# Will this change to a Trainium2 kernel pass its check?

The kernel runs 3 model parts in a row (retnet, hunyuan, clip) on the 8 cores of one Trainium2 chip. It is written with Tile and Bass and kept as a source tree under src/, which a build step joins into one file. The check builds it, runs it in the instruction-level simulator with the race detector on, and compares the outputs with a reference. The source before the change passes.

## The change

~~~diff
--- a/src/hunyuan/layer.py
+++ b/src/hunyuan/layer.py
@@ -77,11 +77,12 @@
     exchanged_tiles(L)
 def project(L):
     L.heads_block = open_block(L, [L.m2, L.xown, L.Kall, L.Vall, *L.mixg], "mod2 xown keys values mix0 mix1")
-    for tt in range(NT):
-        L.before.store(tt)
     L.wm2, plan_m2 = plan_wmod(L, "w_mod2", 22 * 128, 11 * 128)
     L.wo, plan_o = plan_square(L, "w_o", rows="(p t) n -> p t n")
-    L.stream.prefetch("text", [plan_m2, plan_text(L), plan_late_vectors(L) + plan_o])
+    L.stream.prefetch("text", [plan_m2, plan_text(L), plan_late_vectors(L)])
+    for tt in range(4, NT):
+        L.before.store(tt)
+    L.stream.prefetch("w_o", [plan_o])
     text_tiles(L)
     run(L, ORDER_QKV, STEPS)
 def attention(L):
--- a/src/retnet/layer.py
+++ b/src/retnet/layer.py
@@ -19,7 +19,7 @@
     "rope": rope, "V": evac_v, "G": evac_g, "s": scores, "fade": fade_scores, "pv": values,
     "ln": norm_stats, "gate": norm_gate, "M": send_mix, "T": turn_mix, "m": share_mix, "o": out_proj, "r": residual,
     "O": chain(out_proj, residual), "X": send_x1, "U": chain(second_rms, up_proj, gelu),
-    "t": turn_hid, "D": down_part, "S": finish,
+    "t": turn_hid, "D": down_part, "S": finish, "store": lambda L, b: L.handover.store(b),
 }
 def start(L):
     start_tiles(L)
--- a/src/schedule.py
+++ b/src/schedule.py
@@ -4,8 +4,9 @@
 from src.hunyuan.plan import modulation_tiles
 from src.retnet import layer as retnet
 BETWEEN = """
-h:begin0 r:U2 h:zero0 r:D1 h:vec0 r:t2 r:S0 r:U3 h:cond0 h:zero1 r:D2 r:t3 r:S1 h:zero2 r:U4 h:mod0
-h:stats0 r:D3 h:apply0 r:t4 r:S2 h:stats1 r:U5 h:tables0 h:finish0 r:D4 h:apply1 r:t5 r:S3 h:stats2 r:D5
+h:begin0 r:U2 h:zero0 r:D1 h:vec0 r:t2 r:S0 r:store0 r:U3 h:cond0 h:zero1 r:D2 r:t3 r:S1 r:store1 h:zero2
+r:U4 h:mod0 h:stats0 r:D3 h:apply0 r:t4 r:S2 r:store2 h:stats1 r:U5 h:tables0 h:finish0 r:D4 h:apply1
+r:t5 r:S3 r:store3 h:stats2 r:D5
 """
 LAST_ROWS = "h:turn0 r:S4 h:bias0 h:qkv0 h:apply2 r:S5 h:norm0 h:stats3 h:apply3"
 def first_layer(R, H):
~~~

## Review

The diff moves calls of before.store from the project step of src/hunyuan/layer.py into the schedule as r:store0 to r:store3, through L.handover.store. Where are handover, before and store defined and used in src/?

~~~text
$ grep -rnE 'handover|before|def store|\.store\(' src
src/retnet/layer.py:2:from src.common.handover import Handover
src/retnet/layer.py:51:def open_handover(L, names, also):
src/retnet/layer.py:53:    L.handover = Handover(L, "handover.first", NB, CW)
src/retnet/layer.py:54:    L.handover.open([f"rows{b}" for b in range(NB)] + names, also)
src/retnet/layer.py:58:    L.handover.all_sent()
src/retnet/start.py:138:        self.empty(lambda n: dve, before=lambda n: n == at["own", NB - 1] and dve.wait_ge(self.sem["sq"], squares),
src/retnet/ffn.py:58:    L.handover.send(b, y, slice(0, CW), f"rows{b}")
src/hunyuan/layer.py:2:from src.common.handover import Handover
src/hunyuan/layer.py:58:    "mod": lambda L, _: modulate(L, L.wm01, [slice(t, D, KT) for t in range(KT)], L.before.block, L.m01, "mod01"),
src/hunyuan/layer.py:72:def take_rows(L, handover, y):
src/hunyuan/layer.py:73:    L.x, L.y, L.before = [handover.rows(tt, D) for tt in range(NT)], y, handover
src/hunyuan/layer.py:81:        L.before.store(tt)
src/hunyuan/layer.py:124:    L.handover = Handover(L, "handover.second", NT, SL)
src/hunyuan/layer.py:125:    L.down_block = L.handover.open([f"{n}{tt}" for n in ("recv", "rows") for tt in range(NT)], also=L.recv)
src/hunyuan/layer.py:135:    L.handover.all_sent()
src/hunyuan/ffn.py:81:    L.handover.send(tt, o[:], slice(0, SL), f"rows{tt}")
src/schedule.py:17:    retnet.open_handover(R, ["mod01"], [H.m01])
src/schedule.py:18:    hunyuan.take_rows(H, R.handover, R.y)
src/schedule.py:35:    clip.both_layers(C, hunyuan.down(H), H.handover)
src/common/handover.py:19:    def store(self, b):
src/common/handover.py:23:    def stores(self):
src/common/handover.py:26:            self.store(b)
src/common/relay.py:24:    def empty(self, engine_of, before=lambda n: None, after=lambda n: None):
src/common/relay.py:27:            before(n + 1)
src/common/memory.py:22:188256  24576  handover.first        retnet.down       hunyuan.qkv
src/common/memory.py:23:113632  16896  handover.second       hunyuan.down      clip.start
src/clip/layer.py:67:def both_layers(L, before, handover):
src/clip/layer.py:68:    L.rows = handover.rows
src/clip/layer.py:70:    first = [("before", before), ("stores", handover.stores()), ("rows", normalise_rows(L)), ("open", open_up(L))]
src/clip/attention.py:120:    for before, pair in zip(PAIRS, PAIRS[1:]):
src/clip/attention.py:122:        yield from mix(L, ch, l, before, s, made[before])
~~~

The grep placed the class in src/common/handover.py, with store at line 19; it is built at src/retnet/layer.py:53 and opened at line 54. What does store wait for, which queue does it use, and which tile does it read?

~~~text
$ cat -n src/common/handover.py | sed -n '1,60p'
1	from src.common.exchange import open_block
2	from src.common.names import BF, CORES, P
3	from src.common.planner import Cost
4	from src.common.tiles import rows
5	class Handover:
6	    def __init__(self, L, area, tiles, cols):
7	        self.L, self.sources = L, []
8	        self.landed = [L.take(area, f"rows{b}", [P, CORES, cols], BF) for b in range(tiles)]
9	    def open(self, names, also=()):
10	        self.block = open_block(self.L, [*also, *self.landed], [*names, "sent"])
11	        return self.block
12	    def send(self, b, src, cols, name):
13	        self.block.share(self.landed[b][:, :, cols], src, name, sent="sent")
14	        self.sources.append(src)
15	    def all_sent(self):
16	        self.block.all_sent("sent", len(self.sources), self.sources)
17	    def rows(self, b, n):
18	        return rows(self.landed[b][:])[:, 0:n]
19	    def store(self, b):
20	        sp = self.L.nc.sync
21	        out = self.L.out[b * P:(b + 1) * P, :].rearrange("t (c d) -> t c d", c=CORES)
22	        sp.dma_start(out=out, in_=self.landed[b][:], cond=self.L.m.index(sp) == 0)
23	    def stores(self):
24	        for b, _ in enumerate(self.landed):
25	            yield Cost(("dma", 0.1), needs=[("landed", b)])
26	            self.store(b)
~~~

The first grep showed handover opened from src/schedule.py:17 and taken at line 18. In what order do the open, take_rows, the BETWEEN steps and project run there?

~~~text
$ cat -n src/schedule.py | sed -n '1,50p'
1	from src.clip import layer as clip
2	from src.common.order import weave
3	from src.hunyuan import layer as hunyuan
4	from src.hunyuan.plan import modulation_tiles
5	from src.retnet import layer as retnet
6	BETWEEN = """
7	h:begin0 r:U2 h:zero0 r:D1 h:vec0 r:t2 r:S0 r:U3 h:cond0 h:zero1 r:D2 r:t3 r:S1 h:zero2 r:U4 h:mod0
8	h:stats0 r:D3 h:apply0 r:t4 r:S2 h:stats1 r:U5 h:tables0 h:finish0 r:D4 h:apply1 r:t5 r:S3 h:stats2 r:D5
9	"""
10	LAST_ROWS = "h:turn0 r:S4 h:bias0 h:qkv0 h:apply2 r:S5 h:norm0 h:stats3 h:apply3"
11	def first_layer(R, H):
12	    retnet.start(R)
13	    retnet.attention(R)
14	    retnet.feed_forward(R)
15	    hunyuan.first_weights(H)
16	    modulation_tiles(H)
17	    retnet.open_handover(R, ["mod01"], [H.m01])
18	    hunyuan.take_rows(H, R.handover, R.y)
19	    layers = {"r": (R, retnet.STEPS), "h": (H, hunyuan.STEPS)}
20	    weave(BETWEEN, layers)
21	    hunyuan.projection_tiles(H)
22	    weave(LAST_ROWS, layers)
23	    retnet.hold_bulk(R)
24	def second_layer(R, H, C):
25	    hunyuan.project(H)
26	    retnet.settle(R)
27	    hunyuan.attention(H)
28	    hunyuan.output(H)
29	    hunyuan.cross(H)
30	    hunyuan.second_norm(H)
31	    clip.prefetch(C)
32	    hunyuan.up(H)
33	    clip.prepare(C)
34	def third_layer(H, C):
35	    clip.both_layers(C, hunyuan.down(H), H.handover)
~~~

The first grep showed handover.first at src/common/memory.py:22 with an address, a size and two phase names. Who else lies on these bytes and until which phase?

~~~text
$ cat -n src/common/memory.py | sed -n '1,70p'
1	STAGES = (
2	    "retnet.start retnet.attention retnet.ffn retnet.down "
3	    "hunyuan.qkv hunyuan.attention hunyuan.query hunyuan.cross hunyuan.up hunyuan.down clip.start clip.layers"
4	).split()
5	END = 212832
6	PLAN = """
7	0       256    ident                 retnet.start      clip.layers
8	
9	256     9632   retnet.keep           retnet.start      retnet.down
10	9888    24672  retnet.xts            retnet.start      retnet.down
11	34560   56320  retnet.proj           retnet.start      retnet.attention
12	34560   36864  retnet.ffn            retnet.ffn        retnet.down
13	71424   16512  retnet.x1             retnet.ffn        retnet.down
14	90880   20480  retnet.right          retnet.start      retnet.attention
15	105216  6144   retnet.hid            retnet.ffn        retnet.down
16	111360  7840   retnet.small          retnet.start      retnet.down
17	119200  11328  retnet.early          retnet.start      retnet.ffn
18	130528  32768  retnet.weights        retnet.start      retnet.ffn
19	163296  49152  retnet.landing        retnet.start      retnet.ffn
20	
21	143200  3072   own_rows              retnet.down       hunyuan.qkv
22	188256  24576  handover.first        retnet.down       hunyuan.qkv
23	113632  16896  handover.second       hunyuan.down      clip.start
24	
25	256     33728  hunyuan.heads         hunyuan.qkv       hunyuan.cross
26	33984   384    hunyuan.rstd          hunyuan.cross     hunyuan.up
27	34560   13824  hunyuan.text          hunyuan.qkv       hunyuan.attention
28	34560   11072  hunyuan.own           hunyuan.query     hunyuan.up
29	45632   2112   hunyuan.x2tok         hunyuan.query     hunyuan.down
30	48384   30976  hunyuan.w_o           hunyuan.qkv       hunyuan.query
31	48384   16896  hunyuan.w_up          hunyuan.cross     hunyuan.up
32	65280   8448   hunyuan.part          hunyuan.up        hunyuan.down
33	79360   8448   hunyuan.residual      hunyuan.query     hunyuan.up
34	88992   8288   hunyuan.qkv           retnet.down       hunyuan.attention
35	97280   6688   hunyuan.bias_rows     retnet.down       hunyuan.qkv
36	97280   15936  hunyuan.scores        hunyuan.attention hunyuan.attention
37	88992   17856  hunyuan.cross         hunyuan.query     hunyuan.cross
38	88992   5632   hunyuan.down          hunyuan.up        hunyuan.down
39	208736  2112   hunyuan.o             hunyuan.down      hunyuan.down
40	96160   2112   hunyuan.xb            hunyuan.up        hunyuan.up
41	106848  4608   hunyuan.up            hunyuan.up        hunyuan.up
42	113632  5632   hunyuan.w_mod2        hunyuan.qkv       hunyuan.qkv
43	119264  11264  hunyuan.norm          retnet.down       hunyuan.qkv
44	113632  16896  hunyuan.gathered      hunyuan.query     hunyuan.up
45	130528  12672  hunyuan.keep          retnet.down       hunyuan.down
46	146400  16896  hunyuan.hT            hunyuan.qkv       hunyuan.qkv
47	163296  11616  hunyuan.w_qkv         retnet.down       hunyuan.qkv
48	143200  30976  hunyuan.w_co          hunyuan.attention hunyuan.cross
49	174880  2112   hunyuan.mixT          hunyuan.query     hunyuan.query
50	143200  16896  hunyuan.recv          hunyuan.down      hunyuan.down
51	174912  11264  hunyuan.w_mod01       retnet.down       hunyuan.qkv
52	176992  30976  hunyuan.w_cq          hunyuan.attention hunyuan.query
53	176992  16896  hunyuan.w_mod345      hunyuan.cross     hunyuan.cross
54	193888  5632   hunyuan.gate          hunyuan.cross     hunyuan.up
55	208736  2112   hunyuan.x1b           hunyuan.query     hunyuan.query
56	176992  16896  hunyuan.w_down        hunyuan.up        hunyuan.down
57	199520  9216   hunyuan.hid           hunyuan.up        hunyuan.down
58	
59	256     20480  clip.w_qkv            hunyuan.up        clip.layers
60	20736   2560   clip.masks            hunyuan.up        clip.layers
61	23296   2048   clip.small            hunyuan.up        clip.layers
62	25344   6400   clip.part             hunyuan.down      clip.layers
63	31744   2240   clip.first            hunyuan.up        clip.start
64	33984   10240  clip.normed           hunyuan.down      clip.start
65	33984   14208  clip.mlp              clip.layers       clip.layers
66	48384   25600  clip.w_up             clip.start        clip.layers
67	73984   12800  clip.h                hunyuan.down      clip.layers
68	86784   1920   clip.recv_c           hunyuan.down      clip.layers
69	88704   6400   clip.norm             clip.start        clip.layers
70	95328   2560   clip.voth             hunyuan.down      clip.layers
~~~

Handover.store issues nc.sync.dma_start from landed[b] to out under a condition, with no explicit wait in that method, and src/schedule.py:20 weaves BETWEEN before project. Hazards to check: a store that blocks nc.sync ahead of a needed send, a receive not yet ordered before the read, and a release of handover.first. In the retnet layer, what do settle, hold_bulk and STEPS do?

~~~text
$ cat -n src/retnet/layer.py | sed -n '1,75p'
1	from src.common.exchange import open_block
2	from src.common.handover import Handover
3	from src.common.names import BF, P
4	from src.common.order import chain, run
5	from src.retnet.config import CW, EARLY, NB, ORDER_ATTN, ORDER_FFN, ORDER_LAST_MIX
6	from src.retnet.ffn import (
7	    down_part, finish, gelu, out_proj, residual, second_rms, send_x1, turn_hid, up_proj,
8	)
9	from src.retnet.loads import load_weights
10	from src.retnet.plan import attention_tiles, ffn_tiles, start_tiles
11	from src.retnet.project import evac_g, evac_v, g_proj, qk_quarter, rope, v_proj
12	from src.retnet.retention import fade_scores, norm_gate, norm_stats, scores, send_mix, share_mix, turn_mix, values
13	from src.retnet.start import startup
14	from src.retnet.stats import hold_pool, later_factors, row_stats, setup_fade, setup_tables
15	STEPS = {
16	    "f": later_factors, "W": load_weights,
17	    **{f"q{q}": qk_quarter(n) for n, q in enumerate("abcd")}, "qk": chain(*map(qk_quarter, range(4))),
18	    "v": v_proj, "g": g_proj,
19	    "rope": rope, "V": evac_v, "G": evac_g, "s": scores, "fade": fade_scores, "pv": values,
20	    "ln": norm_stats, "gate": norm_gate, "M": send_mix, "T": turn_mix, "m": share_mix, "o": out_proj, "r": residual,
21	    "O": chain(out_proj, residual), "X": send_x1, "U": chain(second_rms, up_proj, gelu),
22	    "t": turn_hid, "D": down_part, "S": finish,
23	}
24	def start(L):
25	    start_tiles(L)
26	    setup_tables(L)
27	    startup(L)
28	    hold_pool(L, 0)
29	    block = open_block(L, [L.xall], "x")
30	    hold_pool(L, 1)
31	    block.share(L.xall[:], L.xown[:], "x")
32	    L.sent_xt = block.trigger
33	    row_stats(L)
34	    setup_fade(L)
35	def attention(L):
36	    attention_tiles(L)
37	    names = [f"mix{b}" for b in L.mr] + [f"x1_{b}" for b in L.x1r]
38	    L.mix_block = open_block(L, [*L.mr.values(), *L.x1r.values()], names)
39	    run(L, ORDER_ATTN, STEPS)
40	    L.stream.hold([L.gaT, L.cols])
41	    run(L, ORDER_LAST_MIX, STEPS)
42	    L.stream.hold([L.mr[b] for b in range(NB // 2)])
43	def feed_forward(L):
44	    ffn_tiles(L)
45	    later = [b for b in L.x1r if b not in EARLY]
46	    names = [f"x1_{b}" for b in later] + [f"part{b}" for b in L.recv]
47	    L.ffn_block = open_block(L, [*(L.x1r[b] for b in later), *L.recv.values()], names)
48	    share_mix(L, NB - 1)
49	    run(L, ORDER_FFN, STEPS)
50	    L.stream.hold([*(L.mr[b] for b in range(NB // 2, NB)), *L.x1r.values()])
51	def open_handover(L, names, also):
52	    L.y = L.take("own_rows", "y", [P, NB, CW], BF)
53	    L.handover = Handover(L, "handover.first", NB, CW)
54	    L.handover.open([f"rows{b}" for b in range(NB)] + names, also)
55	def hold_bulk(L):
56	    L.stream.hold(L.recv.values())
57	def settle(L):
58	    L.handover.all_sent()
~~~

Handover.open calls open_block, imported from src/common/exchange.py at line 1, and send calls share on the block it returns. Which engines, semaphores and queues appear in that file?

~~~text
$ grep -rnE 'def |wait_ge|nc\.sync|semaphore|\bsp\.|gpsimd|pool\.' src/common/exchange.py
6:    def __init__(self, m):
9:    def open(self, landing, names, **how):
16:def open_block(L, landing, names, **how):
19:    def __init__(self, m, cc, names):
22:    def share(self, dst, src, name, **how):
24:    def send(self, dst, src, name, sent=None, alone=False, **how):
29:    def all_sent(self, sent, n, sources):
30:        inc = self.m.nc.gpsimd.remote_dma_broadcast_local_sem_inc
~~~

How do share, sent and the tile ordering of the landed rows work there?

~~~text
$ cat -n src/common/exchange.py | sed -n '1,80p'
1	from contextlib import ExitStack
2	from src.common.names import CHIP
3	from src.common.tiles import rows, slots
4	RING, STREAMS = 36, 4
5	class Exchange:
6	    def __init__(self, m):
7	        self.m, self.scope, self.opened = m, ExitStack(), 0
8	        m.stack.push(self.scope)
9	    def open(self, landing, names, **how):
10	        self.scope.close()
11	        how = dict(stream=f"turn{self.opened % STREAMS}" if self.opened else "first") | how
12	        cc = self.scope.enter_context(self.m.tc.collective(
13	            replica_groups=CHIP, sems=len(names) if self.opened else RING, shared_outs=[t[:] for t in landing], **how))
14	        self.opened += 1
15	        return Block(self.m, cc, names)
16	def open_block(L, landing, names, **how):
17	    return L.m.exchange.open(landing, names.split() if isinstance(names, str) else names, **how)
18	class Block:
19	    def __init__(self, m, cc, names):
20	        self.m, self.cc = m, cc
21	        self.slots = dict(zip(names, list(cc.sems)[-len(names):]))
22	    def share(self, dst, src, name, **how):
23	        self.send(slots(dst), rows(src), name, repeat="R p f -> S p R f", **how)
24	    def send(self, dst, src, name, sent=None, alone=False, **how):
25	        slot, local = self.slots[name], self.slots.get(sent)
26	        inc = self.cc.remote_dma_broadcast_einops(dst, src, remote_sem=slot, local_sem=local, **how)
27	        self.cc.wait_inc(slot, inc, acquire=[dst], block_collective=alone)
28	        self.trigger = self.cc.last_trigger
29	    def all_sent(self, sent, n, sources):
30	        inc = self.m.nc.gpsimd.remote_dma_broadcast_local_sem_inc
31	        self.cc.wait_inc(
32	            self.slots[sent], n * inc, acquire_for_writing=[t[:] for t in sources], block_collective=True)
~~~

The collective wait_inc at src/common/exchange.py:27 acquires the landed tile, and retnet/layer.py:53-58 names rows slots and all_sent; the lines did not show what wait_inc costs a reader on nc.sync. The diff also splits a stream.prefetch and adds the name w_o. Where are prefetch, hold and the names text and w_o defined and consumed?

~~~text
$ grep -rnE 'class |def (prefetch|hold|weave|run|take|index|plan_late_vectors|plan_text|plan_square)|prefetch\(|stream\.|"text"|"w_o"' src
src/retnet/stats.py:19:def hold_pool(L, n):
src/retnet/config.py:13:        "w_q": cols, "w_k": cols, "w_v": cols, "w_g": cols, "w_o": cols, "w_up": cols, "w_down": (ALL_AXES, None),
src/retnet/layer.py:40:    L.stream.hold([L.gaT, L.cols])
src/retnet/layer.py:42:    L.stream.hold([L.mr[b] for b in range(NB // 2)])
src/retnet/layer.py:50:    L.stream.hold([*(L.mr[b] for b in range(NB // 2, NB)), *L.x1r.values()])
src/retnet/layer.py:55:def hold_bulk(L):
src/retnet/layer.py:56:    L.stream.hold(L.recv.values())
src/retnet/start.py:19:    with L.stream.section("startup", first_loads(L), done) as loaded:
src/retnet/start.py:37:class Squares:
src/retnet/start.py:52:class Feed(Relay):
src/retnet/plan.py:25:class RetNet(Layer):
src/retnet/loads.py:37:    L.stream.load([
src/retnet/loads.py:38:        Load(L.wo[:], L.ins["w_o"].rearrange("(h p j) n -> p h j n", p=P, j=NE)),
src/hunyuan/layer.py:35:    L.stream.prefetch("first", [plan_m01, plan_wqkv(L)])
src/hunyuan/layer.py:50:    L.stream.later("wm345", plan_m345 + plan_up(L), L.Vall)
src/hunyuan/layer.py:56:    "vec": lambda L, _: L.stream.load(plan_cond(L) + bias_rows(L) + head_rows(L)), "cond": lambda L, _: silu_cond(L),
src/hunyuan/layer.py:64:    "warm": lambda L, n: L.warm(n), "text": text_turn,
src/hunyuan/layer.py:67:    "open": lambda L: L.stream.open_gate(L.gate, L.Vall, L.nc.gpsimd), "o": o_group,
src/hunyuan/layer.py:72:def take_rows(L, handover, y):
src/hunyuan/layer.py:83:    L.wo, plan_o = plan_square(L, "w_o", rows="(p t) n -> p t n")
src/hunyuan/layer.py:84:    L.stream.prefetch("text", [plan_m2, plan_text(L), plan_late_vectors(L) + plan_o])
src/hunyuan/layer.py:89:    L.gate = L.stream.gate("heads_arrived")
src/hunyuan/layer.py:92:    L.stream.prefetch("cross", [plan_cq, plan_co[:4], L.gate, plan_co[4:]])
src/hunyuan/layer.py:113:    L.stream.later("w_down", plan_down(L), L.rall)
src/hunyuan/text.py:13:    L.memT = L.at("text", "memT", [P, 8, M_TXT], BF, 4096)
src/hunyuan/text.py:15:        tp = L.bank("text", [P, 4, 256], BF)
src/hunyuan/plan.py:8:class Hunyuan(Layer):
src/hunyuan/loads.py:25:def plan_text(L):
src/hunyuan/loads.py:26:    L.memx = L.at("text", "memx", [P, 2, D_TXT], BF)
src/hunyuan/loads.py:27:    L.wckv = L.at("text", "wckv", [P, 2, 8, SL], BF, 8192)
src/hunyuan/loads.py:31:def plan_square(L, name, rows="(t p) n -> p t n", per=2):
src/hunyuan/loads.py:51:def plan_late_vectors(L):
src/schedule.py:31:    clip.prefetch(C)
src/common/handover.py:5:class Handover:
src/common/arena.py:9:class Arena:
src/common/arena.py:26:class Area:
src/common/arena.py:33:    def take(self, name, shape, dtype):
src/common/arena.py:40:class Ring:
src/common/arena.py:46:class Tenant:
src/common/arena.py:54:    def take(self, area, name, shape, dtype=F32):
(79 lines in all)
~~~

That grep pointed to RetNet(Layer) at src/retnet/plan.py:25 and cut its list at 40 lines, so the stream class was not shown. Here Handover is built with the RetNet layer L, so store writes L.out and L.recv sits beside it: where is recv placed, and until when?

~~~text
$ cat -n src/retnet/plan.py | sed -n '20,80p'
20	    "bn": ("small", [P, 6], F32, 2), "mv": ("small", [P, 2], F32, 2), "x1b": ("small", [P, CW], BF, 2),
21	    "x1junk": ("small", [P, CW], BF, 1), "mixT": ("small", [P, NE, P], BF, 4), "x1s": ("small", [P, X1_W], U16, 3),
22	    "sg": ("right", [P, DV], BF, 3), "pT": ("right", [P, NB, P], BF, 2), "mixg": ("right", [P, DV], BF, 2),
23	    "hid": ("hid", [P, DV], BF, 2), "hidT": ("hid", [P, NE, P], BF, 3), "part": ("ffn", [P, D], BF, 3),
24	}
25	class RetNet(Layer):
26	    def __init__(self, m, ins, out):
27	        super().__init__(m, Tenant(m.arena, "retnet"), ins, out)
28	        for name in TILES.split():
29	            setattr(self, name, {})
30	        self.rings = {n: self.mem.ring(area, n, *how) for n, (area, *how) in RINGS.items()}
31	def start_tiles(L):
32	    take, at = L.take, L.at
33	    L.ones = at("landing", "ones", [P, 512], BF, ROOM_ONES)
34	    L.gap = at("landing", "gap", [P, T], F32, ROOM_GAP)
35	    L.neghalf = take("keep", "neghalf", [P, 1])
36	    L.gaT = take("keep", "gaT", [P, CORES, NJ])
37	    L.cols = take("keep", "own_cols", [P, 2 * NJ + 1])
38	    L.gmT, L.ld = L.cols[:, NJ:2 * NJ], L.cols[:, 2 * NJ:2 * NJ + 1]
39	    L.sums = take("keep", "sums", [P, len(FIRST), GRANULES])
40	    L.mse, L.rs, L.rv, L.leps, L.mse16 = (take("keep", n, [P, NB]) for n in ("mse", "rs", "rv", "leps", "mse16"))
41	    L.xs = take("keep", "xs", [P, NB, CW], BF)
42	    L.xr = at("landing", "xr", [P, len(FIRST), D], BF, ROOM_XR)
43	    L.cs = [at("landing", n, [P, NB, P], BF, ROOM_CS + i * 1536) for i, n in enumerate(("cos_rows", "sin_rows"))]
44	    L.turn = [take("proj", n, [P, NB, P], BF) for n in ("cosT", "sinT")]
45	    L.ga8 = at("landing", "ga8", [CORES, CW], BF, ROOM_GA8)
46	    L.own = at("landing", "own_rows", [1, 2 * CW + 2], BF, ROOM_OWN)
47	    L.squares = at("landing", "squares", [P, 2 * CW], BF, ROOM_SQ)
48	    L.xT = {b: at("xts", f"xT{b}", [P, CORES, NJ, P], BF, b * XT_ROOM) for b in FIRST}
49	    L.xown = at("landing", "xown", [P, LATER_W], U16, ROOM_XST)
50	    L.xall = at("xts", "xall", [P, CORES, LATER_W], U16, len(FIRST) * XT_ROOM)
51	    for name, n in (("wq", DK), ("wk", DK), ("wv", DV), ("wg", DV)):
52	        setattr(L, name, take("proj", name, [P, CORES, NJ, n], BF))
53	    L.rope_parts = [L.mem.ring("proj", f"rope{i}", [P, 2, P], F32, 1) for i in range(4)]
54	def attention_tiles(L):
55	    L.wo = L.take("weights", "wo", [P, H, NE, CW], BF)
56	    L.wup = L.take("weights", "wup", [P, CORES, NJ, DV], BF)
57	    for b in range(NB):
58	        L.mr[b] = L.at("landing", f"mr{b}", [P, H, NE, P], BF, b * MIX_ROOM)
59	    for b in EARLY:
60	        L.x1r[b] = L.take("early", f"x1r{b}", [P, CORES, X1_W], U16)
61	def x1_tile(L, b):
62	    if b in EARLY:
63	        return L.take("keep", f"x1_{b}", [P, CW])
64	    return L.at("xts", f"x1_{b}", [P, CW], F32, X1_ROOM + b * 1024)
65	def ffn_tiles(L):
66	    L.sums4 = L.at("xts", "sums4", [P, CORES // 2, CW], F32, SUM_ROOM)
67	    for b in range(NB):
68	        L.recv[b] = L.take("ffn", f"recv{b}", [P, CORES, CW], BF)
69	        if b not in EARLY:
70	            L.x1r[b] = L.take("x1", f"x1r{b}", [P, CORES, X1_W], U16)
~~~

src/retnet/plan.py:65-70 places recv in the ffn area and the later x1r in x1, areas that src/common/memory.py:12-13 keeps to retnet.down; hunyuan.w_o at memory.py:30 covers part of these bytes. Since src/retnet/layer.py:56 holds recv on the stream and the diff splits its prefetch, which file of src/common defines hold and prefetch?

~~~text
$ grep -rnE 'class Stream|def (hold|prefetch|section|later|load|gate|open_gate|weave|run|step)|held|tile_critical|\bhold' src/common
src/common/stream.py:13:class Stream:
src/common/stream.py:20:    def section(self, name, groups, done):
src/common/stream.py:28:        with self.m.nc.named_scope("load_" + name), self.m.tc.tile_critical(name=name, done=done):
src/common/stream.py:39:    def prefetch(self, name, plan):
src/common/stream.py:42:    def load(self, loads, after=None, depth=None):
src/common/stream.py:51:    def later(self, name, loads, arrived):
src/common/stream.py:53:            self.hold([arrived])
src/common/stream.py:55:    def hold(self, tiles):
src/common/stream.py:57:    def gate(self, name):
src/common/stream.py:59:    def open_gate(self, gate, tile, engine):
src/common/stream.py:68:    def loads(self, src):
src/common/order.py:2:def run(L, order, steps):
src/common/order.py:6:def weave(order, layers):
src/common/order.py:17:    def step(L, *args, **kw):
src/common/vectors.py:8:    def load(self, name, src, rows, at=None, cols=slice(None), queue="bulk"):
src/common/planner.py:4:        self, *ops, join=False, side=False, bank=None, banks=1, hold=None, keep=False, free=False,
src/common/planner.py:7:        self.ops, self.join, self.side, self.hold = ops, join, side, hold
src/common/planner.py:20:    def run(self, start, cost):
src/common/planner.py:33:        self.holding, self.index = [], 0
src/common/planner.py:57:    def run(self, strands):
src/common/planner.py:69:    def step(self, s, at):
src/common/planner.py:70:        c, t, held = s.cost, at, NEVER
src/common/planner.py:75:            if i == (len(c.ops) - 1 if c.hold is None else c.hold):
src/common/planner.py:76:                held = t
src/common/planner.py:78:            taken = [[NEVER if c.keep else held] for _ in range(c.banks)]
src/common/planner.py:80:            s.holding += taken if c.keep else []
src/common/planner.py:82:            for cell in s.holding:
src/common/planner.py:83:                cell[0] = held
src/common/planner.py:84:            s.holding = []
~~~

The grep placed the stream class at src/common/stream.py:13, with section at line 20 opening a tile_critical at line 28, prefetch at 39 and hold at 55. On which engine do the sections issue their loads, and which semaphores do they wait for?

~~~text
$ cat -n src/common/stream.py | sed -n '1,80p'
1	from contextlib import contextmanager
2	from dataclasses import dataclass
3	from src.common.names import BF, P
4	from src.common.order import after as start_after, seen_by
5	RING = 36
6	@dataclass
7	class Load:
8	    out: object
9	    src: object
10	    queue: str = "bulk"
11	    tile: object = None
12	    behind: object = None
13	class Stream:
14	    def __init__(self, m):
15	        self.m, nc = m, m.nc
16	        self.ring = [m.tc.alloc_semaphore(f"load{i}") for i in range(RING)]
17	        self.turn, self.flight = 0, []
18	        self.queues = {"bulk": nc.sync, "small": nc.scalar, "own": nc.gpsimd}
19	    @contextmanager
20	    def section(self, name, groups, done):
21	        loads = {n: group for n, group in groups.items() if isinstance(group, list)}
22	        assert len(loads) <= RING
23	        sems = {n: self.ring[(self.turn + i) % RING] for i, n in enumerate(loads)}
24	        self.turn += len(loads)
25	        for n, group in loads.items():
26	            tiles = {id(load.tile): load.tile for load in group if load.tile is not None}
27	            done[sems[n], 16 * len(group)] = list(tiles.values())
28	        with self.m.nc.named_scope("load_" + name), self.m.tc.tile_critical(name=name, done=done):
29	            for n, group in groups.items():
30	                if n not in loads:
31	                    self.queues["bulk"].wait_ge(group, 1)
32	                    continue
33	                for load in group:
34	                    queue, src = self.queues[load.queue], load.src() if callable(load.src) else load.src
35	                    if load.behind:
36	                        queue.wait_ge(sems[load.behind], 16 * len(loads[load.behind]))
37	                    queue.dma_start(out=load.out, in_=src).then_inc(sems[n], 16)
38	            yield sems
39	    def prefetch(self, name, plan):
40	        with self.section("load_" + name, dict(enumerate(plan)), {}):
41	            pass
42	    def load(self, loads, after=None, depth=None):
43	        for load in loads:
44	            one = self.queues[load.queue].dma_start(out=load.out, in_=load.src)
45	            if after is not None:
46	                start_after(self.m, one, after)
47	            if depth and len(self.flight) >= depth:
48	                start_after(self.m, one, self.flight[-depth], reason="limit the weight loads in flight")
49	            if depth:
50	                self.flight.append(one)
51	    def later(self, name, loads, arrived):
52	        with self.m.nc.named_scope("load_" + name):
53	            self.hold([arrived])
54	            self.load(loads)
55	    def hold(self, tiles):
56	        seen_by(self.queues["bulk"], tiles)
57	    def gate(self, name):
58	        return self.m.tc.alloc_semaphore(name)
59	    def open_gate(self, gate, tile, engine):
60	        seen_by(engine, [tile]).then_inc(gate, 1)
61	class Tiled:
62	    def __init__(self, L, area, n, cols, per):
63	        self.per = per
64	        cuts = [(k0, min(per, n - k0)) for k0 in range(0, n, per)]
65	        self.chunks = [(k0, k, L.at(area, area, [P, k, cols], BF, 2 * cols * k0)) for k0, k in cuts]
66	    def row(self, kt):
67	        return self.chunks[kt // self.per][2][:, kt % self.per, :]
68	    def loads(self, src):
69	        return [Load(t[:], src[:, k0:k0 + k, :], tile=t) for k0, k, t in self.chunks]
~~~

src/common/stream.py:23 gives each group that is a list one semaphore, and lines 25-27 register as done the tiles whose Load names a tile. The section at lines 28-37 issues bulk loads on nc.sync. Splitting plan_late_vectors from plan_o therefore changes a group, its count and its list of tiles. Does each late vector name its own tile, and does any Load wait behind a group number?

~~~text
$ cat -n src/hunyuan/loads.py | sed -n '1,70p'
1	from src.common.names import BF, P
2	from src.common.stream import Load, Tiled
3	from src.common.tiles import row_of
4	from src.common.vectors import Stack
5	from src.hunyuan.config import D, D_TXT, E, HID, HT, KT, SL
6	def plan_cond(L):
7	    L.cond = L.keep("cond", [1, SL], BF)
8	    return [Load(L.cond[:], L.ins["cond"][:, :], "small", L.cond)]
9	def plan_wmod(L, area, c0, n, pieces=1):
10	    m = n // pieces
11	    src, out, plan, late = L.ins["w_mod"], [], [], []
12	    for i in range(pieces):
13	        wa = L.at(area, "wma", [P, m], BF, 4 * i * m)
14	        wb = L.at(area, "wmb", [48, m], BF, 4 * i * m + 2 * m)
15	        cols = slice(c0 + i * m, c0 + i * m + m)
16	        plan.append(Load(wa[:], src[0:128, cols], tile=wa))
17	        late.append(Load(wb[:], src[128:176, cols], tile=wb))
18	        out.append((wa, wb))
19	    return out, plan + late
20	def plan_wqkv(L):
21	    for i in range(3):
22	        L.wqkv[i] = L.take("w_qkv", "wqkv", [P, KT, SL], BF)
23	    return [Load(L.wqkv[i][:], L.ins[n].rearrange("(p t) n -> p t n", t=KT), tile=L.wqkv[i])
24	            for i, n in enumerate(("w_q", "w_k", "w_v"))]
25	def plan_text(L):
26	    L.memx = L.at("text", "memx", [P, 2, D_TXT], BF)
27	    L.wckv = L.at("text", "wckv", [P, 2, 8, SL], BF, 8192)
28	    weights = [Load(L.wckv[:, i, :, :], L.ins[n].rearrange("(p t) n -> p t n", t=8), tile=L.wckv)
29	               for i, n in enumerate(("w_ck", "w_cv"))]
30	    return [Load(L.memx[:], L.ins["mem"].rearrange("(t p) n -> p t n", p=P), tile=L.memx), *weights]
31	def plan_square(L, name, rows="(t p) n -> p t n", per=2):
32	    w = Tiled(L, name, KT, D, per)
33	    return w, w.loads(L.ins[name].rearrange(rows, p=P))
34	def plan_up(L):
35	    L.wup = Tiled(L, "w_up", KT, HID, 3)
36	    return L.wup.loads(L.ins["w_up"].rearrange("(t p) n -> p t n", p=P))
37	def plan_down(L):
38	    L.wdn = Tiled(L, "w_down", HT, D, 2)
39	    return L.wdn.loads(L.ins["w_down"].rearrange("(t p) n -> p t n", p=P))
40	def bias_rows(L):
41	    ins = L.ins
42	    L.bm01r = L.take("bias_rows", "bm01r", [1, 2 * D], BF)
43	    L.bqkvr = L.take("bias_rows", "bqkvr", [1, 3 * SL], BF)
44	    return [Load(L.bm01r[:], row_of(ins["b_mod"][0:2 * D]), "small")] + [
45	        Load(L.bqkvr[:, i * SL:(i + 1) * SL], row_of(ins[n]), "small") for i, n in enumerate(("b_q", "b_k", "b_v"))]
46	def head_rows(L):
47	    ins, heads = L.ins, Stack(L, "keep", "headT", 20, E)
48	    L.heads = heads
49	    return [heads.load(n, row_of(ins[n]), 1, queue="small") for n in ("g_qn", "g_kn", "g_cqn", "g_ckn")] + [
50	        heads.load("b_cq", ins["b_cq"].rearrange("(h e) -> h e", e=E), 16, queue="small")]
51	def plan_late_vectors(L):
52	    ins, vec, loads = L.ins, Stack(L, "keep", "vecT", 83), []
53	    L.vec = vec
54	    for name, lo in (("b_mod", 2 * D), ("b_o", 0), ("b_co", 0), ("b_down", 0), ("b_up", 0)):
55	        n = ins[name].shape[0] // 128 - lo // 128
56	        loads.append(vec.load(name, ins[name][lo:lo + 128 * n].rearrange("(m p) -> m p", p=128), n))
57	    L.bckv = L.keep("bckv", [P, 2 * SL], BF)
58	    return loads + [Load(L.bckv[:, i * SL:(i + 1) * SL], row_of(ins[n]).to_broadcast([P, SL]), tile=L.bckv)
59	                    for i, n in enumerate(("b_ck", "b_cv"))]
~~~

src/hunyuan/loads.py:58 gives the bias rows their own tile bckv, line 33 takes the w_o tiles from Tiled, and no Load printed there sets behind, so the split leaves no link by group number; vec.load at line 56 was not opened. The shift of the 36-semaphore ring and the wait inserted on nc.sync also stay open. Does the changed kernel pass the check?

## Verdict

1. The change issues stores of row blocks 0 to 3 during BETWEEN, each after its S step, leaves blocks from 4 on to project, and splits plan_o from the late vectors. 2. Arrival: Handover.store (handover.py:19-22) reads landed[b]; Block.send registers wait_inc with acquire of that tile (exchange.py:27). Each store follows the same block's S step, and ffn.py:58 sends that block, so the read keeps its guard, likely inserted by Tile. 3. Blocking: the store is on nc.sync, also the bulk queue (stream.py:18). An S step precedes its store in the order on each core, and the mod01 and w_qkv prefetch is requested before BETWEEN (schedule.py:15). No cycle was seen, but the S body and the scheduler were not read. 4. Memory: handover.first stays to hunyuan.qkv (memory.py:22), so earlier reads lie inside its life. Text and w_o overlap retnet.ffn (memory.py:12, 27, 30), but hold_bulk puts the recv hold on nc.sync before project (schedule.py:23). 5. Semaphores: the split takes one more of 36 ring entries (stream.py:23-24). Counts follow each group (line 27). bckv and w_o name their own tiles; the vector stack was not read. Reuse of the shifted ring is open. 6. The weightiest risk is a wait for a remote row on nc.sync. It likely ends, since the sending step does not come after it. Outcome: likely passes.

Forecast: passes.

## The check

~~~text
tile_stack_retnet_hunyuan_clip.py: 49 modules, 2852 lines
Relative error of output 0 in the simulator: 4.580e-03
Relative error of output 1 in the simulator: 5.368e-03
Relative error of output 2 in the simulator: 6.748e-03
1 passed
~~~

## What the pass rests on

The changed kernel passes with all three outputs compared. Whether nc.sync reads a landed row only after its arrival rests on wait_inc at src/common/exchange.py:27, registered by the S step ahead of each store step. On which lines of the library does wait_inc treat acquire?

~~~text
$ grep -rnE 'def wait_inc|acquire|shared_outs' lib/concourse/tile.py
(library or docs, not printed)
~~~

The grep pointed to wait_inc in lib/concourse/tile.py, lines 727 to 801, and to a sentence about earlier accesses of acquired buffers at line 755. How is an access of an acquired buffer treated when it is issued before the wait_inc for that buffer?

~~~text
$ cat -n lib/concourse/tile.py | sed -n '727,804p'
(library or docs, not printed)
~~~

Line 58 of src/retnet/ffn.py sends the row block. What else does the finish step do, and does it write or read anything that a store issued ahead of it would meet?

~~~text
$ cat -n src/retnet/ffn.py | sed -n '36,60p'
36	    L.nc.scalar.activation(L.hid[b][:], L.u_ps[b][:], ACTF.Gelu_apprx_tanh, scale=L.rs2[b][:])
37	def turn_hid(L, b):
38	    L.hidT[b] = L.rings["hidT"].next()
39	    turn_strided(L, L.bank("hidT", [P, NE, P], BF), L.hid[b], NE, L.hidT[b])
40	def down_part(L, b):
41	    part = L.rings["part"].next()
42	    for c0 in range(0, D, DV):
43	        cols = slice(c0, c0 + DV)
44	        ps = summed(L, "d", [P, DV], [(L.hidT[b][:, j, :], L.wdn[j][:, cols]) for j in range(NE)])
45	        L.nc.scalar.copy(part[:, cols], ps[:])
46	    L.ffn_block.send(L.recv[b][:], part[:], f"part{b}", rearrange="R p (S n) -> S p R n", sizes={"n": CW})
47	def finish(L, b):
48	    add, r, y = L.nc.vector.tensor_tensor, L.recv[b], L.y[:, b, :]
49	    if b < SUM_ON_PE:
50	        t = L.sums4
51	        add(out=t[:], in0=r[:, 0:4, :], in1=r[:, 4:8, :], op=ALU.add)
52	        add(out=t[:, 0:2, :], in0=t[:, 0:2, :], in1=t[:, 2:4, :], op=ALU.add)
53	        add(out=t[:, 0, :], in0=t[:, 0, :], in1=t[:, 1, :], op=ALU.add)
54	        total = t[:, 0, :]
55	    else:
56	        total = summed(L, "sum", [P, CW], [(L.ident[:], r[:, c, :]) for c in range(CORES)])[:]
57	    add(out=y, in0=total, in1=L.x1[b][:], op=ALU.add)
58	    L.handover.send(b, y, slice(0, CW), f"rows{b}")
~~~

The docstring of wait_inc in lib/concourse/tile.py says of the buffers in acquire, which the peers wrote, that what this core reads or writes of them later waits for the arrivals, and line 58 of src/retnet/ffn.py is reached at the end of the S step. Does the store of rows0 fail when the order lists it one step before that send?

In BETWEEN r:S0 stands ahead of r:store0. S0 calls Handover.send (src/retnet/ffn.py:58), whose Block.send registers wait_inc with acquire of landed[0] (src/common/exchange.py:27), so the later nc.sync store waits for the rows of the cores. With the two steps swapped the marker comes after the store, so no declared arrival of rows0 precedes that read. Core 0, worker 1, should read landed[0] in handover.first before any row has arrived, where the bytes are unwritten or belong to an earlier tensor of retnet.landing.

~~~diff
--- a/src/schedule.py
+++ b/src/schedule.py
@@ -4,7 +4,7 @@
 from src.hunyuan.plan import modulation_tiles
 from src.retnet import layer as retnet
 BETWEEN = """
-h:begin0 r:U2 h:zero0 r:D1 h:vec0 r:t2 r:S0 r:store0 r:U3 h:cond0 h:zero1 r:D2 r:t3 r:S1 r:store1 h:zero2
+h:begin0 r:U2 h:zero0 r:D1 h:vec0 r:t2 r:store0 r:S0 r:U3 h:cond0 h:zero1 r:D2 r:t3 r:S1 r:store1 h:zero2
 r:U4 h:mod0 h:stats0 r:D3 h:apply0 r:t4 r:S2 r:store2 h:stats1 r:U5 h:tables0 h:finish0 r:D4 h:apply1
 r:t5 r:S3 r:store3 h:stats2 r:D5
 """
~~~

Bad read: the build should pass, and in the run worker 1 should stop at the store of rows0 on nc.sync, src/common/handover.py:22, likely with a message of uninitialized or potentially conflicting bytes in SBUF.

~~~text
tile_stack_retnet_hunyuan_clip.py: 49 modules, 2852 lines
E   concourse.bass_interp.WorkerFailure: Worker process crashed during simulation: 1 (exit code 1)
E   Worker 1 raised RuntimeError: Attempt to read data for sbuf tensor rows0_259_1802 (id: 206) accessed memory that's potentially conflicting with
E     - mr3_46_619 (debug: Some(OpDebugInfo(OpDebugInfoData { op_name: None, tensorizer_id: None, filename: Some("tile_stack_retnet_hunyuan_clip.py"), lineno: Some(269), bass_funcname: Some("common_arena__Arena.place"), kernel_name: Some("test_tile_stack_retnet_hunyuan_clip:timed_kernel"), 
E    [len(self.mem_ids) = 790]
E   caused by RuntimeError: in instruction I-1895: OpDebugInfo(OpDebugInfoData { op_name: None, tensorizer_id: None, filename: Some("tile_stack_retnet_hunyuan_clip.py"), lineno: Some(1741), bass_funcname: Some("common_handover__Handover.store"), kernel_name: Some("test_tile_stack_retnet_hunyuan_clip:timed_kernel"), 
1 failed
~~~

## Why

In src/schedule.py each r:store step of the change follows the r:S step of its block. That step, finish in src/retnet/ffn.py, ends with handover.send at line 58, which reaches cc.wait_inc with acquire=[dst] at src/common/exchange.py:27, so the nc.sync read in Handover.store comes after the declared arrivals. With r:store0 listed ahead of r:S0, worker 1 failed in Handover.store: its read of rows0 met bytes of mr3, a tile of retnet.landing. That run bears out the order for block 0, but it moved send and wait_inc together; the runs do not isolate these two, the other blocks, the prefetch split or the semaphore ring. For block 0 of handover.first, the source before the change and the version that passed list the store after the send and wait_inc; the version that listed it before them failed.

Read before the verdict: src/common/handover.py:1-60, src/schedule.py:1-50, src/common/memory.py:1-70, src/retnet/layer.py:1-75, src/common/exchange.py:1-80, src/retnet/plan.py:20-80, src/common/stream.py:1-80, src/hunyuan/loads.py:1-70.
